# Will this change to a Trainium2 kernel pass its check?

The kernel runs 3 model parts in a row (stable3, qwenmoe, mobilellm) on the 8 cores of one Trainium2 chip. It is written with Tile and Bass and kept as a source tree under src/, which a build step joins into one file. The check builds it, runs it in the instruction-level simulator with the race detector on, and compares the outputs with a reference. The source before the change passes.

## The change

~~~diff
--- a/src/common/stream.py
+++ b/src/common/stream.py
@@ -48,7 +48,9 @@
         count, parts, source = load.pieces[i]
         tile = cx.arena.ring(f"{load.name}_{i}", (count, *load.inner), BF, at, parts)
         with cx.tc.tile_critical(done={(sem, 16): [tile]}, name=f"load {load.name} {i}") as section:
-            cx.nc.sync.dma_start(out=tile[:], in_=source(cx.ins)).then_inc(sem, 16)
+            src = source(cx.ins)
+            out = tile[:] if src.shape == tile[:].shape else tile[:].rearrange("p (i j) f -> p i (j f)", i=src.shape[1])
+            cx.nc.sync.dma_start(out=out, in_=src).then_inc(sem, 16)
         if load.hold and i == 0:
             after(cx, section, cx.exchange.arrivals[load.hold], "the exchange has the DMA engines to itself")
         under_way = 0
--- a/src/mobilellm/plan.py
+++ b/src/mobilellm/plan.py
@@ -77,7 +77,7 @@
     Bank("y2.sum", 1, (D // G,), F32, G * OWN),
 ]
 def _head(name):
-    yield HEAD, 128, lambda ins: ins[f"mobilellm_{name}"][:1024].rearrange("(p j) f -> p j f", j=HEAD)
+    yield HEAD, 128, lambda ins: ins[f"mobilellm_{name}"][:1024].rearrange("(i p j) f -> p i (j f)", p=128, j=2)
     yield 1, 128, lambda ins: ins[f"mobilellm_{name}"][1024:].unsqueeze(1)
 def _rows(name):
     return lambda ins: ins[f"mobilellm_{name}"][:, :].rearrange("(j p) f -> p j f", p=128)
--- a/src/mobilellm/prepare.py
+++ b/src/mobilellm/prepare.py
@@ -6,7 +6,8 @@
     attention, mlp = cx.ins["mobilellm_g_a"], cx.ins["mobilellm_g_m"]
     for i, gain in enumerate((attention, mlp)):
         nc.sync.dma_start(out=cx.m_grows[J * i : J * (i + 1)], in_=gain.rearrange("(j p) -> j p", p=128))
-    nc.sync.dma_start(out=cx.m_gh[:, :HEAD], in_=attention[:1024].rearrange("(p j) -> p j", j=HEAD))
+    pairs = cx.m_gh[:, :HEAD].rearrange("p (i j) -> p i j", j=2)
+    nc.sync.dma_start(out=pairs, in_=attention[:1024].rearrange("(i p j) -> p i j", p=128, j=2))
     nc.sync.dma_start(out=cx.m_gh[:, HEAD:], in_=attention[1024:].rearrange("(p j) -> p j", j=1))
     for i, name in enumerate(("mobilellm_cos", "mobilellm_sin")):
         nc.sync.dma_start(out=cx.m_turn[i : i + 1], in_=cx.ins[name][0:1, :])
--- a/src/qwenmoe/gateup.py
+++ b/src/qwenmoe/gateup.py
@@ -1,23 +1,29 @@
 from src.common import glu
 from src.common.lines import Section
-from src.qwenmoe.config import EXPERTS, J, ROUTED, ROWS, STARTS
+from src.qwenmoe.config import EXPERTS, HALF, J, ROUTED, ROWS, STARTS
 SPANS = ((slice(0, 2), ROWS[0]), (slice(2, 3), ROWS[2]))
-def _product(cx, load, bank):
-    for j in range(J):
-        w = cx.stream.at(load, j)
+def _name(t):
+    return f"q.{'up' if t % 2 else 'gate'}{t // 2}"
+def _product(cx, t, bank, part):
+    first = HALF * "ab".index(part)
+    for j in range(first, first + HALF):
+        w = cx.stream.at(_name(t), j)
         for c, rows in enumerate(ROWS):
             last = cx.nc.tensor.matmul(
-                bank[:rows, c], w[:, STARTS[c] : STARTS[c] + rows], cx.q_xg[:, j],
+                bank[:rows, c], w[:, STARTS[c] : STARTS[c] + rows], cx.q_xg[part][:, j - first],
                 start=j == 0 and c == 0, stop=j == J - 1, skip_group_check=True,
             )
     return last
-def first(cx):
+def first_halves(cx):
     a = cx.arena
-    cx.q_hid, cx.q_gu = [a.sb(f"q.hid{e}") for e in range(EXPERTS)], [a.ps("q.gu0")]
-    _product(cx, "q.gate0", cx.q_gu[0])
+    cx.q_hid, cx.q_gu = [a.sb(f"q.hid{e}") for e in range(EXPERTS)], [a.ps(f"q.gu{b}") for b in range(3)]
+    for t in range(3):
+        _product(cx, t, cx.q_gu[t], "a")
+def second_half(cx):
+    _product(cx, 0, cx.q_gu[0], "b")
 def pipeline(cx):
     nc, a = cx.nc, cx.arena
-    banks, tmps = [*cx.q_gu, a.ps("q.gu1"), a.ps("q.gu2")], [a.sb("q.tmp0"), a.sb("q.tmp1")]
+    banks, tmps = cx.q_gu, [a.sb("q.tmp0"), a.sb("q.tmp1")]
     made, read = {0: None}, {}
     def view(t):
         return lambda span, rows: banks[t % 3][:rows, span]
@@ -25,9 +31,11 @@
         def product(t):
             if t - 3 in read:
                 s.dve.wait(nc.tensor, read[t - 3])
-            load = f"q.{'up' if t % 2 else 'gate'}{t // 2}"
-            made[t] = s.pe.mark(_product(cx, load, banks[t % 3]))
-            s.uses(s.pe, cx.stream.all(load))
+            for part in "ab" if t > 2 else "b":
+                last = _product(cx, t, banks[t % 3], part)
+            made[t] = s.pe.mark(last)
+            tiles = cx.stream.all(_name(t))
+            s.uses(s.pe, tiles if t > 2 else tiles[len(tiles) // 2 :])
         product(1)
         for e in range(EXPERTS):
             tmp = tmps[e % 2]
@@ -38,8 +46,8 @@
             s.uses(s.dve, [cx.q_hid[e]])
             if e + 1 < EXPERTS:
                 product(2 * e + 3)
-        s.uses(s.pe, [*banks, cx.q_xg])
+        s.uses(s.pe, [*banks, *cx.q_xg.values()])
         s.uses(s.act, tmps)
         s.uses(s.dve, [*banks, *tmps, cx.q_r])
-    cx.stream.retire(*(f"q.{name}{e}" for e in range(EXPERTS) for name in ("gate", "up")))
+    cx.stream.retire(*(_name(t) for t in range(2 * EXPERTS)))
 
--- a/src/qwenmoe/norm.py
+++ b/src/qwenmoe/norm.py
@@ -1,42 +1,49 @@
 from concourse import bass
 from src.common.base import ACT, ALU
-from src.common.norms import row_rms
+from src.common.norms import rsqrt
 from src.qwenmoe.config import D, HALF, J, ROUTED, T
 def load(cx):
     nc, a = cx.nc, cx.arena
-    cx.q_g = a.sb("q.g")
-    gains = cx.ins["qwenmoe_g_m"].rearrange("(h p j) -> p h j", h=2, j=HALF)
-    nc.sync.dma_start(out=cx.q_g[:].rearrange("p (h j) -> p h j", h=2), in_=gains)
-    cx.q_gates = a.sb("q.gates")
+    cx.q_grows, cx.q_gates = a.sb("q.grows"), a.sb("q.gates")
+    nc.sync.dma_start(out=cx.q_grows[:], in_=cx.ins["qwenmoe_g_m"].rearrange("(j p) -> j p", p=128))
     nc.sync.dma_start(out=cx.q_gates[:], in_=cx.ins["qwenmoe_gates"][:, :])
 def prepare(cx):
     nc, a = cx.nc, cx.arena
-    bank = a.ps("q.gatesB")
+    bank, turned = a.ps("q.gatesB"), a.ps("q.gT")
     for e in range(ROUTED):
         nc.tensor.matmul(bank[:, e], cx.q_gates[:, e : e + 1].to_broadcast([T, 128]), cx.eye[:T, :T], start=True, stop=True)
-    cx.q_gatesB, cx.q_pick = a.sb("q.gatesB"), a.sb("q.pick")
+    nc.tensor.transpose(turned[:], cx.q_grows[:], cx.eye[:J, :J])
+    cx.q_gatesB, cx.q_g, cx.q_pick = a.sb("q.gatesB"), a.sb("q.g"), a.sb("q.pick")
+    nc.vector.tensor_copy(cx.q_g[:], turned[:])
     nc.vector.tensor_copy(cx.q_gatesB[:], bank[:])
     nc.gpsimd.tensor_copy(cx.q_pick[:], cx.eye[:T, bass.ds(cx.pool_id // 2 * 12, 12)])
-def norm(cx):
-    nc, a = cx.nc, cx.arena
-    cx.q_xg, cx.q_sq = a.sb("q.xg"), a.sb("q.sq")
-    banks = [a.ps(f"q.xT{b}") for b in (4, 5, 6, 7)]
-    for j in range(J):
-        part = cx.x1["ab"[j // HALF]]
-        nc.tensor.transpose(banks[j // 4][:, j % 4], part[:, j % HALF : D // 2 : HALF], cx.eye[:T, :T])
-    for i in range(4):
-        span, other = slice(4 * i, 4 * i + 4), slice(4 * (i ^ 1), 4 * (i ^ 1) + 4)
-        nc.vector.tensor_tensor(cx.q_xg[:, span], banks[i][:], cx.q_g[:, span].unsqueeze(2).to_broadcast([128, 4, T]), ALU.mult)
-        nc.scalar.activation(cx.q_sq[:, other], banks[i ^ 1][:], ACT.Square)
+    cx.q_xg, cx.q_sums = {}, {}
+def norm(cx, part):
+    nc, a, h = cx.nc, cx.arena, "ab".index(part)
+    xg, sq, sums = a.sb(f"q.xg{part}"), a.sb(f"q.sq{part}"), a.sb(f"q.sums{part}")
+    banks = [a.ps(f"q.xT{b}") for b in ((4, 5), (6, 7))[h]]
+    for j in range(HALF):
+        nc.tensor.transpose(banks[j // 4][:, j % 4], cx.x1[part][:, 128 * j : 128 * (j + 1)], cx.eye[:T, :T])
+    for i in range(2):
+        span, other = slice(4 * i, 4 * i + 4), slice(4 * (1 - i), 4 * (1 - i) + 4)
+        g = cx.q_g[:, HALF * h + 4 * i : HALF * h + 4 * i + 4].unsqueeze(2).to_broadcast([128, 4, T])
+        nc.vector.tensor_tensor(xg[:, span], banks[i][:], g, ALU.mult)
+        nc.scalar.activation(sq[:, other], banks[1 - i][:], ACT.Square)
+    cx.q_xg[part], cx.q_sums[part] = xg, (sq, sums)
+def add_squares(cx, part):
+    sq, sums = cx.q_sums[part]
+    left, right, n = sq[:, : HALF // 2], sq[:, HALF // 2 :], HALF // 2
+    while n:
+        cx.nc.vector.tensor_tensor(sums[:, :n], left, right, ALU.add)
+        n //= 2
+        left, right = sums[:, :n], sums[:, n : 2 * n]
 def factors(cx):
     nc, a = cx.nc, cx.arena
-    cx.q_r, sums, left, right = a.sb("q.r"), a.sb("q.sums"), cx.q_sq[:, : J // 2], cx.q_sq[:, J // 2 :]
-    r, n = cx.q_r, J // 2
-    while n:
-        nc.vector.tensor_tensor(sums[:, :n], left, right, ALU.add)
-        n //= 2
-        left, right = sums[:, :n], sums[:, n : 2 * n]
-    row_rms(cx, r[:, ROUTED], a.ps("q.stats")[:], sums, 1, D)
+    cx.q_r, bank = a.sb("q.r"), a.ps("q.stats")
+    r = cx.q_r
+    for i, (_, sums) in enumerate(cx.q_sums.values()):
+        nc.tensor.matmul(bank[:], cx.ones[:], sums[:, 0], start=i == 0, stop=i == 1)
+    rsqrt(cx, r[:, ROUTED], bank[:], 1.0 / D, cx.eps[:])
     row = r[:, ROUTED].unsqueeze(1).to_broadcast([128, ROUTED, T])
     nc.vector.tensor_tensor(r[:, :ROUTED], cx.q_gatesB[:], row, ALU.mult)
 
--- a/src/qwenmoe/output.py
+++ b/src/qwenmoe/output.py
@@ -12,7 +12,7 @@
     a, x1, slots = cx.arena, cx.x1, cx.x2_slots
     cx.x2, cx.x2h = a.ps("x2.sum"), a.ps("x2.sumh")
     blocks = [[x[:, 128 * j : 128 * (j + 1)] for j in range(n)] for x, n in ((x1["a"], 8), (x1["b"], A - 8))]
-    chunks = [[x[:, j:1024:8] for j in range(8)] for x in (x1["a"], slots)]
+    chunks = [[x[:, 256 * i + j : 256 * (i + 1) : 2] for i in range(4) for j in range(2)] for x in (x1["a"], slots)]
     add_blocks(cx, [cx.x2], [*blocks[0], *blocks[1]], cx.q_pick[:])
     add_blocks(cx, [cx.x2h], [*chunks[0], *blocks[1]], cx.q_pick[:])
     from_token_rows(cx, [cx.x2], slots, cx.rows_of[12][:], fresh=False)
--- a/src/qwenmoe/plan.py
+++ b/src/qwenmoe/plan.py
@@ -5,15 +5,16 @@
 from src.qwenmoe.config import A, D, EXPERTS, F, HALF, J, NEXT, ROUTED, STARTS, T
 BUFFERS = [
     Buf("q.gates", (ROUTED,), BF, "setup", "prepare", T),
-    Buf("q.g", (J,), BF, "setup", "q.norm"),
+    Buf("q.grows", (128,), BF, "setup", "prepare", J),
+    Buf("q.g", (J,), BF, "prepare", "q.norm"),
     Buf("q.gatesB", (ROUTED, T), F32, "prepare", "q.factors"),
-    Buf("q.xg", (J, T), BF, "q.norm", "q.gateup"),
-    Buf("q.sq", (J, T), BF, "q.norm", "q.factors"),
-    Buf("q.sums", (J // 2, T), BF, "q.norm", "q.factors"),
+    *[Buf(f"q.xg{p}", (HALF, T), BF, "q.norma", "q.gateup") for p in "ab"],
+    *[Buf(f"q.sq{p}", (HALF, T), BF, "q.norma", "q.factors") for p in "ab"],
+    *[Buf(f"q.sums{p}", (HALF // 2, T), BF, "q.norma", "q.factors") for p in "ab"],
     Buf("q.r", (EXPERTS, T), F32, "q.factors", "q.gateup"),
     Buf("q.tmp0", (3, T), F32, "q.gateup", "q.gateup"),
     Buf("q.tmp1", (3, T), F32, "q.gateup", "q.gateup"),
-    *[Buf(f"q.hid{e}", (3, T), BF, "q.norm", "q.downb") for e in range(EXPERTS)],
+    *[Buf(f"q.hid{e}", (3, T), BF, "q.norma", "q.downb") for e in range(EXPERTS)],
     Buf("q.pick", (12,), BF, "prepare", "x2.take", T),
     Buf("x2.part", (A, T), BF, "q.downa", "x2"),
     Buf("x2.rows", (NEXT,), BF, "x2", "x2.take", T),
@@ -28,6 +29,7 @@
 ]
 BANKS = [
     Bank("q.gatesB", 6, (ROUTED, T)),
+    Bank("q.gT", 3, (J,), BF),
     *[Bank(f"q.xT{b}", b, (4, T), BF) for b in (4, 5, 6, 7)],
     Bank("q.stats", 3, (T,)),
     *[Bank(f"q.gu{b}", b, (3, T)) for b in range(3)],
@@ -45,13 +47,10 @@
 def gate_up_loads():
     for e in range(EXPERTS):
         for name in ("gate", "up"):
-            def half(ins, h, name=name, e=e):
+            def source(ins, name=name, e=e):
                 w = ins[f"qwenmoe_w_{name}"][e] if e < ROUTED else ins[f"qwenmoe_w_s{name[0]}"][:, :]
-                return w.rearrange("(h p j) f -> h p j f", h=2, j=HALF)[h]
-            steps = [0, 4, HALF] if e < 2 else [0, HALF]
-            yield Load(f"q.{name}{e}", (F,), [
-                piece for h in range(2) for piece in pieces(128, steps, lambda ins, half=half, h=h: half(ins, h))
-            ])
+                return w.rearrange("(j p) f -> p j f", p=128)
+            yield Load(f"q.{name}{e}", (F,), pieces(128, range(0, J + 1, 4), source))
 def down_loads(part, experts):
     lo, hi = PARTS[part]
     for e in experts:
--- a/src/schedule.py
+++ b/src/schedule.py
@@ -64,7 +64,8 @@
     ("x1b", partial(s_output.share, part="b")),
     ("prepare", q_norm.prepare, m_prepare.gains, m_prepare.angles, m_prepare.rope_matrix, m_prepare.picks, consts.spreads, m_output.pick,
      s_output.pick_spread, s_output.keep_warm),
-    ("q.norm", q_norm.norm, q_gateup.first),
+    ("q.norma", partial(q_norm.norm, part="a"), partial(q_norm.add_squares, part="a"), q_gateup.first_halves),
+    ("q.norm", partial(q_norm.norm, part="b"), q_gateup.second_half, partial(q_norm.add_squares, part="b")),
     ("q.factors", q_norm.factors, tables.silu),
     ("q.gateup", q_gateup.pipeline, tables.log_exp),
     ("q.downa", q_down.down_a),
~~~

## Review

The change splits the Qwen norm into q.norma and q.norm, lets that norm read x1 in contiguous 128-column chunks, and re-lays loads. This look asks how the stream places ring pieces and counts its semaphore, which the new load pieces and patched dma_start touch.

~~~text
$ cat -n src/common/stream.py | sed -n '1,77p'
1	from src.common.arena import RING
2	from src.common.base import BF
3	from src.common.order import after
4	SEMS = 8
5	WINDOW = 1_500_000
6	class Load:
7	    def __init__(self, name, inner, pieces):
8	        self.name, self.inner, self.pieces, self.hold, self.window = name, tuple(inner), list(pieces), None, WINDOW
9	    def bytes_of(self, count):
10	        n = 2 * count
11	        for d in self.inner:
12	            n *= d
13	        return -(-n // 32) * 32
14	    @property
15	    def bytes(self):
16	        return sum(self.bytes_of(count) for count, _, _ in self.pieces)
17	def pieces(rows, steps, source):
18	    for lo, hi in zip(steps, steps[1:]):
19	        yield hi - lo, rows, lambda ins, lo=lo, hi=hi: source(ins)[:, lo:hi]
20	class Stream:
21	    def __init__(self, cx, loads, aside):
22	        self.cx, self.loads, self.tiles, self.aside = cx, loads, {}, aside
23	        self.sems = [cx.tc.alloc_semaphore(f"stream{i}") for i in range(SEMS)]
24	        self.next, self.live, self.head, self.started = 0, [], 0, []
25	        self.advance()
26	    def fits(self, start, size):
27	        return all(start + size <= a or b <= start for a, b, _ in self.live)
28	    def advance(self):
29	        while self.next < len(self.loads):
30	            load = self.loads[self.next]
31	            if load.hold and load.hold not in self.cx.exchange.arrivals:
32	                return
33	            start = self.head if self.head + load.bytes <= RING else 0
34	            if not self.fits(start, load.bytes):
35	                return
36	            for small in self.aside.get(load.name, ()):
37	                small(self.cx)
38	            self.live.append((start, start + load.bytes, load.name))
39	            self.head = start + load.bytes
40	            self.tiles[load.name] = [self.start(load, i, at) for i, at in enumerate(self.offsets(load, start))]
41	            self.next += 1
42	    def offsets(self, load, start):
43	        for count, _, _ in load.pieces:
44	            yield start
45	            start += load.bytes_of(count)
46	    def start(self, load, i, at):
47	        cx, sem = self.cx, self.sems[len(self.started) % SEMS]
48	        count, parts, source = load.pieces[i]
49	        tile = cx.arena.ring(f"{load.name}_{i}", (count, *load.inner), BF, at, parts)
50	        with cx.tc.tile_critical(done={(sem, 16): [tile]}, name=f"load {load.name} {i}") as section:
51	            cx.nc.sync.dma_start(out=tile[:], in_=source(cx.ins)).then_inc(sem, 16)
52	        if load.hold and i == 0:
53	            after(cx, section, cx.exchange.arrivals[load.hold], "the exchange has the DMA engines to itself")
54	        under_way = 0
55	        for earlier, size in reversed(self.started):
56	            if under_way >= load.window:
57	                after(cx, section, earlier, "at most so many bytes under way")
58	                break
59	            under_way += size
60	        self.started.append((section, parts * load.bytes_of(count)))
61	        return tile, count
62	    def all(self, *names):
63	        for name in names:
64	            assert name in self.tiles, f"{name} is not loaded yet; live: {[n for _, _, n in self.live]}"
65	        return [tile for name in names for tile, _ in self.tiles[name]]
66	    def at(self, name, index):
67	        assert name in self.tiles, f"{name} is not loaded yet; live: {[n for _, _, n in self.live]}"
68	        for tile, count in self.tiles[name]:
69	            if index < count:
70	                return tile[:, index]
71	            index -= count
72	        raise IndexError(name)
73	    def retire(self, *names):
74	        for name in names:
75	            del self.tiles[name]
76	        self.live = [x for x in self.live if x[2] not in names]
77	        self.advance()
~~~

This look asks what Section declares to Tile, and what orders accesses inside it.

~~~text
$ cat -n src/common/lines.py | sed -n '1,48p'
1	class Line:
2	    def __init__(self, sem):
3	        self.sem, self.count = sem, 0
4	    def mark(self, ins):
5	        ins.then_inc(self.sem, 1)
6	        self.count += 1
7	        return self.count
8	    def wait(self, engine, value):
9	        engine.wait_ge(self.sem, value)
10	class Section:
11	    def __init__(self, cx, name, warm=None):
12	        self.cx, self.name, self.done, self.warm = cx, name, {}, warm and cx.arena.ps(warm)
13	        if not hasattr(cx, "line_sems"):
14	            cx.line_sems = {n: cx.tc.alloc_semaphore(f"line_{n}") for n in ("pe", "act", "dve")}
15	    def __enter__(self):
16	        self.pe, self.act, self.dve = (Line(self.cx.line_sems[n]) for n in ("pe", "act", "dve"))
17	        self.guard = self.cx.tc.tile_critical(done=self.done, name=self.name)
18	        self.guard.__enter__()
19	        return self
20	    def uses(self, line, tiles):
21	        self.done.setdefault((line.sem, line.count), []).extend(tiles)
22	    def beat(self, columns=256):
23	        self.cx.nc.tensor.matmul(self.warm[:, :columns], self.cx.eye[:], self.cx.dull[:, :columns], start=True, stop=True)
24	    def __exit__(self, *error):
25	        if self.warm is not None:
26	            self.uses(self.pe, [self.warm, self.cx.eye, self.cx.dull])
27	        return self.guard.__exit__(*error)
28	def pump(cx, name, groups, reads, warm=None, every=0):
29	    nc, count = cx.nc, 0
30	    with Section(cx, name, warm) as s:
31	        for i, (matmuls, bank, copies) in enumerate(groups):
32	            for dst, w, x, start, stop in matmuls:
33	                if every and count % every == 0:
34	                    s.beat()
35	                count += 1
36	                last = nc.tensor.matmul(dst, w, x, start=start, stop=stop, skip_group_check=True)
37	            value = s.pe.mark(last)
38	            on_act = (len(groups) - i) % 2
39	            engine, line = (nc.scalar, s.act) if on_act else (nc.vector, s.dve)
40	            copy = nc.scalar.copy if on_act else nc.vector.tensor_copy
41	            s.pe.wait(engine, value)
42	            for some in copies:
43	                for _, out, view in some:
44	                    ins = copy(out, view)
45	                line.mark(ins)
46	                s.uses(line, [tile for tile, _, _ in some])
47	            s.uses(line, [bank])
48	        s.uses(s.pe, reads)
~~~

The diff shows the pipeline partly. Hazards to settle: bank 0 to 2 held earlier, a read of gate0 with made[0] None, and stream semaphore reuse. This look asks the exact order of waits and reads in the pipeline.

~~~text
$ cat -n src/qwenmoe/gateup.py | sed -n '1,44p'
1	from src.common import glu
2	from src.common.lines import Section
3	from src.qwenmoe.config import EXPERTS, J, ROUTED, ROWS, STARTS
4	SPANS = ((slice(0, 2), ROWS[0]), (slice(2, 3), ROWS[2]))
5	def _product(cx, load, bank):
6	    for j in range(J):
7	        w = cx.stream.at(load, j)
8	        for c, rows in enumerate(ROWS):
9	            last = cx.nc.tensor.matmul(
10	                bank[:rows, c], w[:, STARTS[c] : STARTS[c] + rows], cx.q_xg[:, j],
11	                start=j == 0 and c == 0, stop=j == J - 1, skip_group_check=True,
12	            )
13	    return last
14	def first(cx):
15	    a = cx.arena
16	    cx.q_hid, cx.q_gu = [a.sb(f"q.hid{e}") for e in range(EXPERTS)], [a.ps("q.gu0")]
17	    _product(cx, "q.gate0", cx.q_gu[0])
18	def pipeline(cx):
19	    nc, a = cx.nc, cx.arena
20	    banks, tmps = [*cx.q_gu, a.ps("q.gu1"), a.ps("q.gu2")], [a.sb("q.tmp0"), a.sb("q.tmp1")]
21	    made, read = {0: None}, {}
22	    def view(t):
23	        return lambda span, rows: banks[t % 3][:rows, span]
24	    with Section(cx, "experts") as s:
25	        def product(t):
26	            if t - 3 in read:
27	                s.dve.wait(nc.tensor, read[t - 3])
28	            load = f"q.{'up' if t % 2 else 'gate'}{t // 2}"
29	            made[t] = s.pe.mark(_product(cx, load, banks[t % 3]))
30	            s.uses(s.pe, cx.stream.all(load))
31	        product(1)
32	        for e in range(EXPERTS):
33	            tmp = tmps[e % 2]
34	            read[2 * e] = glu.shape(cx, s, SPANS, view(2 * e), tmp, cx.q_r[:, ROUTED], made[2 * e])
35	            if e + 1 < EXPERTS:
36	                product(2 * e + 2)
37	            read[2 * e + 1] = glu.finish(cx, s, SPANS, view(2 * e + 1), tmp, cx.q_r[:, e], cx.q_hid[e], made[2 * e + 1])
38	            s.uses(s.dve, [cx.q_hid[e]])
39	            if e + 1 < EXPERTS:
40	                product(2 * e + 3)
41	        s.uses(s.pe, [*banks, cx.q_xg])
42	        s.uses(s.act, tmps)
43	        s.uses(s.dve, [*banks, *tmps, cx.q_r])
44	    cx.stream.retire(*(f"q.{name}{e}" for e in range(EXPERTS) for name in ("gate", "up")))
~~~

Lines 34 and 37 of gateup.py call glu, which gets the gate and up banks in the pipeline. This look asks which engine reads each bank and which mark it waits on.

~~~text
$ cat -n src/common/glu.py | sed -n '1,33p'
1	from src.common.base import ACT, ALU
2	def over_chunks(row, like):
3	    return row.unsqueeze(1).to_broadcast(list(like.shape))
4	def shape(cx, s, spans, gate, tmp, row, made):
5	    nc = cx.nc
6	    if row is None:
7	        s.pe.wait(nc.scalar, made)
8	        for span, rows in spans:
9	            ins = nc.scalar.activation(tmp[:rows, span], gate(span, rows), ACT.Silu)
10	        return s.act.mark(ins)
11	    if made:
12	        s.pe.wait(nc.vector, made)
13	    for span, rows in spans:
14	        bank = gate(span, rows)
15	        ins = nc.vector.tensor_tensor(tmp[:rows, span], bank, over_chunks(row[:rows], bank), ALU.mult)
16	    value = s.dve.mark(ins)
17	    s.dve.wait(nc.scalar, value)
18	    for span, rows in spans:
19	        ins = nc.scalar.activation(tmp[:rows, span], tmp[:rows, span], ACT.Silu)
20	    s.act.mark(ins)
21	    return value
22	def finish(cx, s, spans, up, tmp, factor, hid, made):
23	    nc = cx.nc
24	    s.act.wait(nc.vector, s.act.count)
25	    if factor is not None:
26	        for span, rows in spans:
27	            out = tmp[:rows, span]
28	            ins = nc.vector.tensor_tensor(out, out, over_chunks(factor[:rows], out), ALU.mult)
29	        s.dve.wait(nc.vector, s.dve.mark(ins))
30	    s.pe.wait(nc.vector, made)
31	    for span, rows in spans:
32	        ins = nc.vector.tensor_tensor(hid[:rows, span], up(span, rows), tmp[:rows, span], ALU.mult)
33	    return s.dve.mark(ins)
~~~

The diff changes the first weights piece and the HEAD gain layout for MobileLLM. This look asks which loads use _head and whether each load tile has three dimensions, since the new rearrange in the stream needs that.

~~~text
$ cat -n src/mobilellm/plan.py | sed -n '79,105p'
79	def _head(name):
80	    yield HEAD, 128, lambda ins: ins[f"mobilellm_{name}"][:1024].rearrange("(p j) f -> p j f", j=HEAD)
81	    yield 1, 128, lambda ins: ins[f"mobilellm_{name}"][1024:].unsqueeze(1)
82	def _rows(name):
83	    return lambda ins: ins[f"mobilellm_{name}"][:, :].rearrange("(j p) f -> p j f", p=128)
84	def _cache(name):
85	    def source(ins):
86	        flat = ins[f"mobilellm_{name}_past"][:, :, :, :].rearrange("b k s e -> (b k s e)")
87	        return flat.rearrange("(g q f) -> q g f", q=128, f=SLOTS * E)
88	    return source
89	def key_loads():
90	    yield Load("m.keys", (SLOTS * E,), pieces(128, [0, 4, GROUPS], _cache("k")))
91	def qkv_loads():
92	    yield Load("m.k", (KV * E,), _head("w_k"))
93	    yield Load("m.v", (KV * E,), _head("w_v"))
94	    yield Load("m.q", (Q,), pieces(128, [0, 3, 6, J], _rows("w_q")))
95	def value_loads():
96	    yield Load("m.vals", (SLOTS * E,), pieces(128, [0, 4, GROUPS], _cache("v")))
97	def out_loads():
98	    yield Load("m.wo", (D,), [
99	        *pieces(128, [0, 2, 4], lambda ins: ins["mobilellm_w_o"][0:512, :].rearrange("(c p) d -> p c d", p=128)),
100	        (1, 64, lambda ins: ins["mobilellm_w_o"][512:576, :].unsqueeze(1)),
101	    ])
102	def mlp_loads():
103	    yield Load("m.gate", (HID,), pieces(128, [0, 3, 6, J], _rows("w_gate")))
104	    yield Load("m.up", (HID,), pieces(128, [0, 3, 6, J], _rows("w_up")))
105	    yield Load("m.down", (D,), pieces(128, range(M + 1), lambda ins: ins["mobilellm_w_down"][:, :].rearrange("(c p) d -> p c d", p=128)))
~~~

Lines 79 to 105 showed _head feeding m.k and m.v, and load tiles of three dimensions; glu line 11 shows the gate0 bank read without a pe wait. This look asks how the present x2 output adds x1 and slot columns, to test the new chunk order against the head layout.

~~~text
$ cat -n src/qwenmoe/output.py | sed -n '1,34p'
1	from src.common.base import ALU
2	from src.common.folds import fold
3	from src.common.rows import add_blocks, from_token_rows, to_token_rows
4	from src.common.transpose import to_rows
5	from src.qwenmoe.config import A, J, T
6	def share(cx):
7	    a = cx.arena
8	    rows = a.sb("x2.rows")
9	    to_token_rows(cx, rows, [a.ps(f"x2.rows{b}") for b in (2, 3, 0)], lambda j: cx.x2_part[:, j])
10	    cx.x2_slots = cx.exchange.send("x2", rows[:])
11	def take(cx):
12	    a, x1, slots = cx.arena, cx.x1, cx.x2_slots
13	    cx.x2, cx.x2h = a.ps("x2.sum"), a.ps("x2.sumh")
14	    blocks = [[x[:, 128 * j : 128 * (j + 1)] for j in range(n)] for x, n in ((x1["a"], 8), (x1["b"], A - 8))]
15	    chunks = [[x[:, j:1024:8] for j in range(8)] for x in (x1["a"], slots)]
16	    add_blocks(cx, [cx.x2], [*blocks[0], *blocks[1]], cx.q_pick[:])
17	    add_blocks(cx, [cx.x2h], [*chunks[0], *blocks[1]], cx.q_pick[:])
18	    from_token_rows(cx, [cx.x2], slots, cx.rows_of[12][:], fresh=False)
19	    add_blocks(cx, [cx.x2h], [*chunks[1], slots[:, 1024:]], cx.rows_of[12][:], fresh=False)
20	def send_rest(cx):
21	    cx.y1_slots = cx.exchange.send("y1.slots", cx.q_part[:].rearrange("p j t -> p (j t)"))
22	def sum_rest(cx):
23	    a = cx.arena
24	    mine = a.sb("y1.mine")
25	    fold(cx, a.ps("y1.sum"), [(cx.spread_of[16], cx.y1_slots)], mine, cx.nc.scalar.copy)
26	    cx.y1 = cx.exchange.send("y1", mine[:])[:].rearrange("p (j t) -> p j t", t=T)
27	def rows(cx):
28	    y = cx.arena.sb("q.y")
29	    def place(i, n, bank):
30	        x = cx.x1["b" if i else "a"][:].rearrange("t (j p) -> t j p", p=128)
31	        out = y[:, 128 * i : 128 * (i + n)].rearrange("t (j p) -> t j p", p=128)
32	        cx.nc.vector.tensor_tensor(out, bank, x, ALU.add)
33	    to_rows(cx, ["q.out6", "q.out7"], [cx.y1[:, j] for j in range(J)], 8, place)
34	    cx.nc.sync.dma_start(out=cx.outs[1][:, :], in_=y[:])
~~~

The diff permutes the head layout in _head, m_gh and the x2h chunks. This look asks which lines of src/ read HEAD, m_gh, x2h, q_g, q_xg, q_sq or q_sums, so that any consumer outside the diff is known.

~~~text
$ grep -rnE 'HEAD|m_gh|x2h|q_g\b|q_xg|q_sq|q_sums|m_xgh|sumh|HALF|\bJ\b =|\bT\b =|\bD\b =' src
src/qwenmoe/gateup.py:10:                bank[:rows, c], w[:, STARTS[c] : STARTS[c] + rows], cx.q_xg[:, j],
src/qwenmoe/gateup.py:41:        s.uses(s.pe, [*banks, cx.q_xg])
src/qwenmoe/norm.py:4:from src.qwenmoe.config import D, HALF, J, ROUTED, T
src/qwenmoe/norm.py:7:    cx.q_g = a.sb("q.g")
src/qwenmoe/norm.py:8:    gains = cx.ins["qwenmoe_g_m"].rearrange("(h p j) -> p h j", h=2, j=HALF)
src/qwenmoe/norm.py:9:    nc.sync.dma_start(out=cx.q_g[:].rearrange("p (h j) -> p h j", h=2), in_=gains)
src/qwenmoe/norm.py:22:    cx.q_xg, cx.q_sq = a.sb("q.xg"), a.sb("q.sq")
src/qwenmoe/norm.py:25:        part = cx.x1["ab"[j // HALF]]
src/qwenmoe/norm.py:26:        nc.tensor.transpose(banks[j // 4][:, j % 4], part[:, j % HALF : D // 2 : HALF], cx.eye[:T, :T])
src/qwenmoe/norm.py:29:        nc.vector.tensor_tensor(cx.q_xg[:, span], banks[i][:], cx.q_g[:, span].unsqueeze(2).to_broadcast([128, 4, T]), ALU.mult)
src/qwenmoe/norm.py:30:        nc.scalar.activation(cx.q_sq[:, other], banks[i ^ 1][:], ACT.Square)
src/qwenmoe/norm.py:33:    cx.q_r, sums, left, right = a.sb("q.r"), a.sb("q.sums"), cx.q_sq[:, : J // 2], cx.q_sq[:, J // 2 :]
src/qwenmoe/config.py:2:J = D // 128
src/qwenmoe/config.py:3:HALF = J // 2
src/qwenmoe/output.py:13:    cx.x2, cx.x2h = a.ps("x2.sum"), a.ps("x2.sumh")
src/qwenmoe/output.py:17:    add_blocks(cx, [cx.x2h], [*chunks[0], *blocks[1]], cx.q_pick[:])
src/qwenmoe/output.py:19:    add_blocks(cx, [cx.x2h], [*chunks[1], slots[:, 1024:]], cx.rows_of[12][:], fresh=False)
src/qwenmoe/plan.py:5:from src.qwenmoe.config import A, D, EXPERTS, F, HALF, J, NEXT, ROUTED, STARTS, T
src/qwenmoe/plan.py:50:                return w.rearrange("(h p j) f -> h p j f", h=2, j=HALF)[h]
src/qwenmoe/plan.py:51:            steps = [0, 4, HALF] if e < 2 else [0, HALF]
src/mobilellm/config.py:2:J = D // 128
src/mobilellm/config.py:3:HEAD = 8
src/mobilellm/plan.py:5:from src.mobilellm.config import COUPLES, D, E, GROUPS, HEAD, HID, J, KV, M, OWN, Q, ROWS, S, SLOTS, T
src/mobilellm/plan.py:58:    Bank("x2.sumh", 5, (J, 12)),
src/mobilellm/plan.py:80:    yield HEAD, 128, lambda ins: ins[f"mobilellm_{name}"][:1024].rearrange("(p j) f -> p j f", j=HEAD)
src/mobilellm/prepare.py:2:from src.mobilellm.config import E, HEAD, J, KV, S, SCALE, SLOTS
src/mobilellm/prepare.py:5:    cx.m_grows, cx.m_gh, cx.m_turn = a.sb("m.grows"), a.sb("m.gh"), a.sb("m.turn")
src/mobilellm/prepare.py:9:    nc.sync.dma_start(out=cx.m_gh[:, :HEAD], in_=attention[:1024].rearrange("(p j) -> p j", j=HEAD))
src/mobilellm/prepare.py:10:    nc.sync.dma_start(out=cx.m_gh[:, HEAD:], in_=attention[1024:].rearrange("(p j) -> p j", j=1))
src/mobilellm/qkv.py:7:    cx.m_own, cx.m_xg, cx.m_xgh, cx.m_sq = a.sb("m.own"), a.sb("m.xg"), a.sb("m.xgh"), a.sb("m.sq")
src/mobilellm/qkv.py:8:    for out, x, g in ((cx.m_xg, cx.x2, cx.m_g[:, 0]), (cx.m_xgh, cx.x2h, cx.m_gh[:])):
src/mobilellm/qkv.py:10:    nc.scalar.activation(cx.m_sq[:], cx.x2h[:], ACT.Square)
src/mobilellm/qkv.py:14:    return cx.stream.at(f"m.{name}", j)[:, lo:hi], (cx.m_xg if name == "q" else cx.m_xgh)[:, j]
~~~

Section enters tc.tile_critical, and gate0's bank is read in it without an inner wait. This look asks what the docs say about tile_critical, its done list and the waits at its entry.

~~~text
$ grep -rnE 'tile_critical|critical|done=' docs
(library or docs, not printed)
~~~

The docs grep pointed to 02-tile.md lines 86 and 118 to 160 for critical sections. This look asks when a section's engines wait for earlier writers of its tiles.

~~~text
$ cat -n docs/trainium-docs/programming-models/02-tile.md | sed -n '84,162p'
(library or docs, not printed)
~~~

Lines 153 and 157 showed that, with done=, Tile orders a body instruction after earlier work on its own tensors, and an increment of a listed semaphore after the earlier section's count on it is full. The diff imports J, HALF, ROWS and STARTS from the Qwen config. This look asks their values, which set the piece sizes, the halves and the 1024-column parts.

~~~text
$ cat -n src/qwenmoe/config.py | sed -n '1,19p'
1	T, D, EPS = 96, 2048, 1e-06
2	J = D // 128
3	HALF = J // 2
4	ROUTED, F = 3, 704 // 2
5	EXPERTS = ROUTED + 1
6	ROWS = [128, 128, 96]
7	STARTS = [0, 128, 256]
8	NEXT_T, NEXT = 48, 1152
9	A = NEXT // 128
10	ALL, PAIR = ("core_a", "core_b", "hbm"), ("core_a", "core_b")
11	SPEC = {
12	    "qwenmoe_w_gate": (PAIR, None, "hbm"),
13	    "qwenmoe_w_up": (PAIR, None, "hbm"),
14	    "qwenmoe_w_down": (PAIR, "hbm", None),
15	    "qwenmoe_w_sg": (None, ALL),
16	    "qwenmoe_w_su": (None, ALL),
17	    "qwenmoe_w_sd": (ALL, None),
18	    "qwenmoe_gates": (None, PAIR),
19	}
~~~

The output take step passes chunks to add_blocks, whose order decides the head column. This look asks how add_blocks indexes the bank.

~~~text
$ cat -n src/common/rows.py | sed -n '1,15p'
1	def to_token_rows(cx, rows, banks, blocks):
2	    nc, first = cx.nc, 0
3	    for bank, copy in zip(banks, (nc.vector.tensor_copy, nc.scalar.copy, nc.vector.tensor_copy)):
4	        n = bank[:].shape[1]
5	        for k in range(n):
6	            nc.tensor.transpose(bank[:, k], blocks(first + k), cx.eye[:])
7	        copy(rows[:, 128 * first : 128 * (first + n)].rearrange("t (k p) -> t k p", p=128), bank[:])
8	        first += n
9	def add_blocks(cx, banks, blocks, matrix, fresh=True):
10	    blocks = iter(blocks)
11	    for bank in banks:
12	        for k in range(bank[:].shape[1]):
13	            cx.nc.tensor.matmul(bank[:, k], next(blocks), matrix, start=fresh and k == 0, stop=True, skip_group_check=True)
14	def from_token_rows(cx, banks, slots, matrix, fresh=True):
15	    add_blocks(cx, banks, [slots[:, lo : lo + 128] for lo in range(0, slots[:].shape[1], 128)], matrix, fresh)
~~~

The config showed J = 16, HALF = 8 and EXPERTS = 4, and add_blocks fills columns in the order of the chunks, so 2i+j matches _head. Three groups now stay open in banks 0 to 2 across stages. This look asks what the docs say of start and of several open groups.

~~~text
$ grep -rnE 'start=True|start=False|zero region|accumulation group|accumulating' docs/trainium-docs/memories
(library or docs, not printed)
~~~

The docs showed that a start=True matmul clears bits in the bank of its output alone, on the 32-partition quadrants that it writes, and that the simulator models this, so the sums begun in banks 0 to 2 are separate. Packing room stays open.

## Verdict

1. The change starts q.gate0, q.up0 and q.gate1 on half a of x1, and permutes the head rows.
2. Layout: weight rows, gains and x2h chunks map column 2i+j, partition p to row 256i+2p+j; qkv.py line 14 gives m_xgh to loads other than q. Qwen uses row 128j+p for x1, gains and weights.
3. Order: gate0 is read without an inner wait (glu.py lines 11 to 15). By 02-tile.md line 153, in a section with done=, a body instruction waits for earlier work on its tensors, so second_half is covered. Later products wait on read[t-3].
4. Banks: q.gu0 to q.gu2 stay in 0 to 2; transposes take 3 and 4 to 7. A start=True matmul clears bits in the bank of its output alone, on the quadrants that it writes, so these starts leave the sums in the other banks alone.
5. Stream: each Qwen gate or up load has four pieces of 4, so the listed half is tiles 2 and 3 for t up to 2. Ring bytes stay 16 * 704 per partition for each of these loads. With done=, an increment of a listed semaphore waits until the earlier section's count on it is full (line 157).
6. Memory: the split xg, sq and sums equal the old bytes (4 + 4 equals 8 for sums). Packing room was not computed and offset reuse was not read; both stay open, with small weight.

Forecast: passes.

## The check

~~~text
tile_stack_stable3_qwenmoe_mobilellm.py: 39 modules, 1369 lines
Relative error of output 0 in the simulator: 3.004e-03
Relative error of output 1 in the simulator: 4.561e-03
Relative error of output 2 in the simulator: 5.979e-03
1 passed
~~~

## What the pass rests on

The changed kernel passed, with relative errors of about 3.0e-03, 4.6e-03 and 6.0e-03. Candidates are the banks kept open from q.norma, and the start flag. This look asks lib/concourse/tile_rust.pyi how a tile placed by offset treats earlier tenants.

~~~text
$ cat -n lib/concourse/tile_rust.pyi | sed -n '108,180p'
(library or docs, not printed)
~~~

The stub lines hold an offset argument of tile, and no rule on earlier tenants. This look asks what the docs say of a tile slot whose earlier tile is still used later, and of its release.

~~~text
$ grep -rnE 'offset=|waiting for tile slot|tile slot|stale|last use' docs/trainium-docs/programming-models/02-tile.md
(library or docs, not printed)
~~~

The docs grep pointed to 02-tile.md line 48: a tile's first write waits for the last use of tiles written earlier on its bytes. This look asks what the same section says if the earlier tile is used again after the later one.

~~~text
$ cat -n docs/trainium-docs/programming-models/02-tile.md | sed -n '46,68p'
(library or docs, not printed)
~~~

This run asks what happens when q.gu2 shares bank 6 with q.xT6.

The change opens q.gu2 in q.norma and keeps its half sum until the section experts, so its bank must stay clear of q.xT6 and q.xT7, which norm writes for part b in between. Banks 0 to 2 give that. With q.gu2 in bank 6, the transposes into q.xT6 must wait for the last use of q.gu2, which is in the section. The section needs q.xgb, made from q.xT6. Each waits on the other, so the build should refuse it as a deadlock.

~~~diff
--- a/src/qwenmoe/plan.py
+++ b/src/qwenmoe/plan.py
@@ -32,7 +32,7 @@
     Bank("q.gT", 3, (J,), BF),
     *[Bank(f"q.xT{b}", b, (4, T), BF) for b in (4, 5, 6, 7)],
     Bank("q.stats", 3, (T,)),
-    *[Bank(f"q.gu{b}", b, (3, T)) for b in range(3)],
+    *[Bank(f"q.gu{i}", b, (3, T)) for i, b in enumerate((0, 1, 6))],
     Bank("q.y0", 4, (5, T)),
     Bank("q.y1", 5, (4, T)),
     Bank("q.y2", 6, (4, T)),
~~~

A deadlock at the build is likely: Tile's scheduler should find q.xT6 waiting for the last use of q.gu2, while the section experts waits for q.xgb; the 8 cores should never run.

~~~text
tile_stack_stable3_qwenmoe_mobilellm.py: 39 modules, 1369 lines
E   concourse.bass_interp.DeadlockException: Deadlock detected!
E   Tile q_xT6_165_1267 (needed by I-1269, InstMatmult from src/qwenmoe/norm.py:26) is waiting for a slot of tag 'offset=12288 bytes=2048 bufs=1 align_bytes=32' of pool 'banks' (bufs=1); all of that tag's slots are held by q_gu2_161_1191.
E   If the tiles on a line above must be live at the same time, raise bufs= for their tag or give some of them another tag.
E   If tiles on the same bytes must be live at the same time, give one of them other bytes, for example with offset= or a larger ring window.
Core 0 deadlocked waiting for tile slot q_xT6_165_1267 (space=PSUM, bytes=262144, tag=Some("offset=12288 bytes=2048 bufs=1 align_bytes=32_banks_98")) in I-1269
(cores stuck: [0]; every core's waits and its program are in check.log)
1 failed
~~~

## Why

In src/qwenmoe/plan.py, q.gu0 to q.gu2 lie in banks 0 to 2 and q.xT4 to q.xT7 in banks 4 to 7. The change's first_halves, in stage q.norma, writes half a's sums into the three q.gu tiles; the section experts in src/qwenmoe/gateup.py still uses them after norm has written q.xT6 and q.xT7 for half b. The changed kernel passed. With q.gu2 moved to bank 6, Tile's scheduler refused the build: q_xT6 waited for a slot held by q_gu2. This bears out the bank choice; the runs do not isolate the row permutation, the stream's pieces or the SBUF placement. In these versions, sums kept in q.gu tiles until experts held with q.xT4 to q.xT7 and q.stats on other banks, and the build failed when q.xT6, written after q.gu2, shared its bank.

Read before the verdict: src/common/stream.py:1-77, src/common/lines.py:1-48, src/qwenmoe/gateup.py:1-44, src/common/glu.py:1-33, src/mobilellm/plan.py:79-105, src/qwenmoe/output.py:1-34, docs/trainium-docs/programming-models/02-tile.md:84-162, src/qwenmoe/config.py:1-19, src/common/rows.py:1-15.
